# Will this change to a Trainium2 kernel pass its check?

The kernel runs 4 model parts in a row (eva02, gmlpl, whispd, pythia410) on the 8 cores of one Trainium2 chip. It is written with Tile and Bass and kept as a source tree under src/, which a build step joins into one file. The check builds it, runs it in the instruction-level simulator with the race detector on, and compares the outputs with a reference. The source before the change passes.

## The change

~~~diff
--- a/src/common/constants.py
+++ b/src/common/constants.py
@@ -10,9 +10,9 @@
         self.power = zone.take("power", [128, 1], F32)
         self.ones = zone.take("ones_row", [1, 128], BF16)
         self.prime = zone.take("prime", [1, 1], F32)
-        self.many = zone.take("ones_rows", [32, 128], BF16)
-        self.even = zone.take("even", [32, 16], BF16)
-        self.odd = zone.take("odd", [1, 16], BF16)
+        self.many = zone.take("ones_rows", [48, 128], BF16)
+        self.even = zone.take("even", [48, 16], BF16)
+        self.odd = zone.take("odd", [48, 16], BF16)
         nc.gpsimd.memset(self.ident32[:], 1.0)
         nc.gpsimd.affine_select(out=self.ident32[:], in_=self.ident32[:], pattern=[[-1, 128]], compare_op=Alu.is_equal, fill=0.0, base=0, channel_multiplier=1)
         nc.vector.tensor_copy(self.ident[:], self.ident32[:])
--- a/src/common/own.py
+++ b/src/common/own.py
@@ -18,7 +18,7 @@
 def add_rows(env, s, k, ps, land, n, a, picks=None):
     for b in range(n):
         for h in range(2):
-            mm = env.nc.tensor.matmul(ps[h], lhsT=picks[:, b, :] if picks else pick(k, n, b, a), rhs=land[:, b, ps.cols(h)], start=False, stop=b == n - 1)
+            mm = env.nc.tensor.matmul(ps[h], lhsT=picks[:, b, :] if picks is not None else pick(k, n, b, a), rhs=land[:, b, ps.cols(h)], start=False, stop=b == n - 1)
     return [s.pe(mm)] * 2
 def sum_rows(env, s, k, ps, land, n, a, seeds):
     seed_rows(env, s, ps, seeds)
--- a/src/eva02/ffn.py
+++ b/src/eva02/ffn.py
@@ -1,8 +1,6 @@
 from concourse.mybir import AluOpType as Alu
 from concourse.mybir import ActivationFunctionType as Act
-from src.common import shared_stats
 from src.common.section import wait
-from src.common.warm import BANK, prime
 from src.eva02 import config as c
 class Gate:
     def __init__(self, env, s, p, k, w, pair_of, free=None):
@@ -50,29 +48,6 @@
         return self.statistics(i, self.product(i, silu))
     def activate(self, i):
         return self.multiply(i, self.silu(i))
-class LastSlot:
-    def __init__(self, env, p, k, w, pair):
-        self.env, self.p, self.k, self.w, self.pair, self.i = env, p, k, w, pair, w.n - 1
-    def start(self, s):
-        self.gate = Gate(self.env, s, self.p, self.k, self.w, {self.i: self.pair})
-        self.gate.biases()
-        for kt in range(c.KT):
-            self.gate.block(kt)
-        prime(self.env, s, self.k, Act.Silu)
-        s.keep([self.gate.done[self.i], self.gate.silu(self.i)], self.env.arena.pairs[self.pair])
-    def multiply(self, s):
-        self.gate.s = s
-        self.made = self.gate.multiply(self.i, None)
-        return self.made
-    def turn_out(self, s):
-        t = s.used[BANK] = shared_stats.turn_out(self.env, s, self.k, self.w.hst, self.w.st_rows, BANK, self.made, s.used.get(BANK))
-        s.keep(t, *self.env.arena.homes([BANK]))
-def normalize(env, s, w, mv_ready):
-    wait(env.nc.vector, mv_ready)
-    for i in range(w.n):
-        t = s.dve(env.nc.vector.tensor_scalar(out=w.hid[:, i, :], in0=w.hid[:, i, :], scalar1=w.mv[:, i, 0:1], scalar2=w.mv[:, i, 1:2], op0=Alu.subtract, op1=Alu.mult))
-    s.keep(t, w.mv, w.hid)
-    return t
 def turn_hidden(env, s, p, k, w, i, bank, ready, on_act):
     nc, cols = env.nc, slice(i * 128, (i + 1) * 128)
     ps = env.arena.bank16(bank, c.FFK * 128, c.FFW).rearrange("p (j n) -> p j n", j=c.FFK)
--- a/src/eva02/own.py
+++ b/src/eva02/own.py
@@ -33,27 +33,28 @@
 def low(env, s, w):
     t = s.pool(env.nc.gpsimd.tensor_tensor(out=w.xo[:], in0=w.x1[:], in1=high(w.x1), op=Alu.subtract))
     s.keep(t, w.x1, w.xo)
-def scale(env, s, p, k, w, bank):
-    nc, n = env.nc, w.own
-    mean, r, shift = (w.mv[:, i:i + 1] for i in range(3))
-    t = power(env, s, r, c.EPS, k.power[:n], s.dve(nc.vector.bn_aggr(out=w.mv[:, 0:2], in_=w.st_own[:])))
+def scale(env, s, p, k, w, bank, slots):
+    nc, rows = env.nc, slice(16 * slots.start, 16 * slots.stop)
+    n = rows.stop - rows.start
+    mean, r, shift = (w.mv[rows, i:i + 1] for i in range(3))
+    t = power(env, s, r, c.EPS, k.power[rows], s.dve(nc.vector.bn_aggr(out=w.mv[rows, 0:2], in_=w.st_own[rows])))
     s.keep(t, w.st_own, k.power)
     wait(nc.vector, t)
-    s.dve(nc.vector.tensor_scalar(out=w.diag[:, 0, :], in0=k.ident[:n, :n], scalar1=r, scalar2=None, op0=Alu.mult))
+    s.dve(nc.vector.tensor_scalar(out=w.diag[rows, 0, :n], in0=k.ident[rows, rows], scalar1=r, scalar2=None, op0=Alu.mult))
     wait(nc.vector, s.dve(nc.vector.tensor_scalar(out=shift, in0=mean, scalar1=r, scalar2=-1.0, op0=Alu.mult, op1=Alu.mult)))
-    t = s.dve(nc.vector.tensor_scalar(out=w.diag[:, 1, :], in0=k.ident[:n, :n], scalar1=shift, scalar2=None, op0=Alu.mult))
+    t = s.dve(nc.vector.tensor_scalar(out=w.diag[rows, 1, :n], in0=k.ident[rows, rows], scalar1=shift, scalar2=None, op0=Alu.mult))
     s.keep(t, w.mv)
-    rows, lin = env.arena.bank(bank, n), env.arena.bank(bank, 64 + n, 16)[:, 64:]
+    spread, lin = env.arena.bank(bank, n), env.arena.bank(bank, 64 + n, 16)[:, 64:]
     wait(nc.tensor, t, s.used.get(bank))
-    nc.tensor.matmul(rows, lhsT=k.many[:n, :], rhs=w.diag[:, 0, :], start=True, stop=True)
-    nc.tensor.matmul(lin, lhsT=k.even[:n, :], rhs=w.diag[:, 1, :], start=True, stop=False)
-    t = s.pe(nc.tensor.matmul(lin, lhsT=k.odd[:], rhs=k.ones[:, :n], start=False, stop=True))
-    s.keep(t, w.diag, k.many, k.even, k.odd, k.ones)
+    nc.tensor.matmul(spread, lhsT=k.many[rows, :], rhs=w.diag[rows, 0, :n], start=True, stop=True)
+    nc.tensor.matmul(lin, lhsT=k.even[rows, :], rhs=w.diag[rows, 1, :n], start=True, stop=False)
+    t = s.pe(nc.tensor.matmul(lin, lhsT=k.odd[rows, :], rhs=k.ident[rows, rows], start=False, stop=True))
+    s.keep(t, w.diag, k.many, k.even, k.odd, k.ident)
     wait(nc.vector, t)
-    for b in range(w.n):
-        s.dve(nc.vector.tensor_tensor(out=w.pick[:, b, :], in0=pick(k, w.n, b), in1=rows, op=Alu.mult))
-    t = s.used[bank] = s.dve(nc.vector.tensor_copy(w.lin[:], lin))
-    s.keep(t, w.pick, w.lin, k.picks[16][0], *env.arena.homes([bank]))
+    for i, b in enumerate(slots):
+        s.dve(nc.vector.tensor_tensor(out=w.pick[:, b, :n], in0=pick(k, len(slots), i), in1=spread, op=Alu.mult))
+    t = s.used[bank] = s.dve(nc.vector.tensor_copy(w.lin[:, rows], lin))
+    s.keep(t, w.pick, w.lin, k.ident, k.picks[16][0], *env.arena.homes([bank]))
 def gain_and_bias(env, s, p, k, banks, free):
     nc, a = env.nc, env.arena
     wait(nc.vector, free)
@@ -72,17 +73,15 @@
     s.keep(u, p.gbrow)
 def seed_ffn(env, s, p, k, w, pair, whole):
     eye = k.ident[:32, :32]
-    seeds = [(k.ones[:, :32], p.brow[1])]
+    seeds = [(k.ones[:, :32], p.brow[1]), (w.lin[:, :32], p.gb)] + [(eye, high(w.x1)), (eye, w.xo)] * whole
+    t = seed_rows(env, s, Halves(env.arena, pair, 32, 512), seeds)
+    s.keep(t, p.brow[1], w.lin, p.gb, k.ones, env.arena.pairs[pair])
     if whole:
-        seeds += [(eye, high(w.x1)), (eye, w.xo), (w.lin[:], p.gb)]
-    t = seed_rows(env, s, Halves(env.arena, pair, 32, 512), seeds)
-    s.keep(t, p.brow[1], k.ones, env.arena.pairs[pair])
-    if whole:
-        s.keep(t, w.x1, w.xo, w.lin, p.gb, k.ident)
+        s.keep(t, w.x1, w.xo, k.ident)
 def sum_ffn(env, s, k, w, pair):
-    ps, picks = Halves(env.arena, pair, 32, 512), getattr(w, "pick", None)
-    ticks = add_rows(env, s, k, ps, w.land, 2, 16, picks)
-    s.keep(ticks[-1], w.land, picks or k.picks[16][0])
+    ps = Halves(env.arena, pair, 32, 512)
+    ticks = add_rows(env, s, k, ps, w.land, 2, 16, w.pick)
+    s.keep(ticks[-1], w.land, w.pick)
     return ps, ticks
 def add_residual(env, s, w, ps, ticks, rows=slice(0, 32)):
     for h in range(2):
@@ -92,9 +91,9 @@
     return t
 def rest(env, s, p, k, w, pair):
     ps = Halves(env.arena, pair, 16, 512)
-    seed_rows(env, s, ps, [(k.ones[:, :16], p.brow[1])])
-    ticks = add_rows(env, s, k, ps, w.land[:, 2:3, :], 1, 16)
-    s.keep(ticks[-1], w.land, k.picks[16][0], p.brow[1], k.ones)
+    seed_rows(env, s, ps, [(k.ones[:, :16], p.brow[1]), (w.lin[:, 32:48], p.gb)])
+    ticks = add_rows(env, s, k, ps, w.land[:, 2:3, :], 1, 16, w.pick[:, 2:3, :16])
+    s.keep(ticks[-1], w.land, w.pick, w.lin, p.gb, p.brow[1], k.ones)
     add_residual(env, s, w, ps, ticks, slice(32, 48))
 def copy_out(env, s, w, ps, ready, pair):
     for h in range(2):
--- a/src/eva02/pieces.py
+++ b/src/eva02/pieces.py
@@ -1,28 +1,56 @@
+from concourse.mybir import AluOpType as Alu
 from concourse.mybir import ActivationFunctionType as Act
 from src.common.section import wait
 from src.eva02 import config as c
 class Pieces:
     def __init__(self, env, p, k, w):
-        self.env, self.nc, self.p, self.k, self.w = env, env.nc, p, k, w
+        self.env, self.nc, self.p, self.k, self.w, self.last = env, env.nc, p, k, w, w.n - 1
     def down(self, fill):
         for j in range(c.FFK):
-            fill.add(lambda s, bank, j=j: self.turn_hidden(s, bank, j))
-        for i in range(self.w.n - 1):
+            fill.add(lambda s, bank, j=j: self.turn_hidden(s, bank, (j,), range(self.last)))
+        for i in range(self.last):
             for h in range(2):
                 fill.add(lambda s, bank, i=i, h=h: self.down_half(s, bank, i, h), needs=i + h == 0)
     def rest(self, fill):
+        for g in range(2):
+            fill.add(lambda s, bank, g=g: self.gate_half(s, bank, g))
+        fill.add(lambda s, bank: self.turn_hidden(s, bank, range(c.FFK), (self.last,)), needs=True)
         for h in range(2):
-            fill.add(lambda s, bank, h=h: self.down_half(s, bank, self.w.n - 1, h))
-    def turn_hidden(self, s, bank, j):
-        nc, p, w = self.nc, self.p, self.w
-        ps = self.env.arena.bank16(bank, w.n * 128, c.FFW)
-        for i in range(w.n):
-            tr = nc.tensor.transpose(ps[:, i * 128:(i + 1) * 128], w.hid[:, i, j * c.FFW:(j + 1) * c.FFW], self.k.ident[:])
+            fill.add(lambda s, bank, h=h: self.down_half(s, bank, self.last, h), needs=h == 0)
+    def gate_half(self, s, bank, g):
+        nc, p, w, i = self.nc, self.p, self.w, self.last
+        ps = self.env.arena.bank(bank, c.FF)
+        nc.tensor.matmul(ps, lhsT=self.k.ones[:], rhs=p.bgu[:, g, :], start=True, stop=False)
+        for kt in range(c.KT):
+            mm = nc.tensor.matmul(ps, lhsT=w.ht[:, kt, i * 128:(i + 1) * 128], rhs=p.wgu[:, kt, g, :], start=False, stop=kt == c.KT - 1)
+        t = s.pe(mm)
+        s.keep(t, w.ht, p.wgu, p.bgu, self.k.ones)
+        yield
+        silu = p.silu[0]
+        if g == 0:
+            wait(nc.scalar, t)
+            u = self.made = s.act(nc.scalar.activation(out=silu[:], in_=ps, func=Act.Silu))
+            self.section = s
+            s.keep(u, silu)
+            return u
+        wait(nc.vector, t, self.made if s is self.section else None)
+        u = s.dve(nc.vector.tensor_tensor(out=w.hid[:, i, :], in0=ps, in1=silu[:], op=Alu.mult))
+        wait(nc.vector, u)
+        v = s.dve(nc.vector.bn_stats(out=w.hst[:, i, :], in_=w.hid[:, i, :]))
+        s.keep(v, w.hid, w.hst, silu)
+        return v
+    def turn_hidden(self, s, bank, blocks, slots):
+        nc, p, w, n = self.nc, self.p, self.w, len(slots) * 128
+        ps = self.env.arena.bank16(bank, len(blocks) * n, c.FFW).rearrange("p (j n) -> p j n", n=n)
+        for at, j in enumerate(blocks):
+            for b, i in enumerate(slots):
+                tr = nc.tensor.transpose(ps[:, at, b * 128:(b + 1) * 128], w.hid[:, i, j * c.FFW:(j + 1) * c.FFW], self.k.ident[:])
         t = s.pe(tr)
+        s.keep(t, w.hid, self.k.ident)
         yield
         wait(nc.scalar, t)
-        u = s.act(nc.scalar.activation(out=w.hidt[:, j, :], in_=ps, func=Act.Identity, scale=p.cols2("g_hid", j), bias=p.cols2("b_hid", j)))
-        s.keep(t, w.hid, self.k.ident)
+        for at, j in enumerate(blocks):
+            u = s.act(nc.scalar.activation(out=w.hidt[:, j, slots[0] * 128:slots[0] * 128 + n], in_=ps[:, at, :], func=Act.Identity, scale=p.cols2("g_hid", j)))
         s.keep(u, w.hidt, p.cols2.cols)
         return u
     def down_half(self, s, bank, i, h):
--- a/src/eva02/plan.py
+++ b/src/eva02/plan.py
@@ -1,7 +1,6 @@
 from src.common.arena import F32
 from src.common.columns import Columns
 from src.common.norm import NormBuffers, STATS
-from src.common.shared_stats import landing
 from src.eva02 import config as c
 class Plan:
     def __init__(self, env, k):
@@ -66,16 +65,11 @@
         self.ln = NormBuffers(zone, f"e_ln2_{w}", own, c.D, k.power)
         self.hid = t(f"e_hid_{w}", [128, n, c.FF])
         self.hst = t(f"e_hst_{w}", [128, n, STATS], F32)
-        if w == "a":
-            self.st_own = t("e_st_own", [own, 8, STATS], F32)
-            self.mv = t("e_mv_a", [own, 3], F32)
-            self.diag = t("e_diag", [own, 2, own])
-            self.pick = t("e_pick", [128, n, own])
-            self.lin = t("e_lin", [16, own])
-        else:
-            self.st_rows = t(f"e_str_{w}", [n * STATS, 128], F32)
-            self.st_all = landing(zone, f"e_sta_{w}", n)
-            self.mv = t(f"e_mv_{w}", [128, n, 2], F32)
+        self.st_own = t(f"e_st_own_{w}", [own, 8, STATS], F32)
+        self.mv = t(f"e_mv_{w}", [own, 3], F32)
+        self.diag = t(f"e_diag_{w}", [own, 2, 32])
+        self.pick = t(f"e_pick_{w}", [128, n, 32])
+        self.lin = t(f"e_lin_{w}", [16, own])
         self.hidt = t(f"e_hidt_{w}", [c.FFW, c.FFK, n * 128])
         self.out = env.arena["link"].take(f"e_out_{w}", [own, c.D])
 
--- a/src/eva02/steps.py
+++ b/src/eva02/steps.py
@@ -1,5 +1,4 @@
 from concourse.mybir import ActivationFunctionType as Act
-from src.common import shared_stats
 from src.common.rows import turn_slots
 from src.common.section import Section, wait
 from src.common.warm import prime, warm
@@ -93,10 +92,6 @@
 def gate(env, k, p, wave, slots, pair_of):
     with Section(env, f"eva_gate_{wave}") as s:
         gate_slots(env, s, k, p, p.w[wave], slots, pair_of)
-def gate_last(env, last):
-    with Section(env, "eva_gate_last") as s:
-        last.start(s)
-        env.rank_on(env.nc.vector)
 def gate_and_down(env, k, p, pair):
     w, wb, pairs = p.w["a"], p.w["b"], env.arena.pairs
     with Section(env, "eva_gate_a") as s:
@@ -117,21 +112,13 @@
             ffn.down_slot(env, s, p, w, i, i, turned[i], hid[i])
         s.keep(own.sum_attention(env, s, k, wb, pair), pairs[pair])
         own.gain_and_bias(env, s, p, k, (6, 7), turned)
-def scale(env, k, p):
-    with Section(env, "eva_scale") as s:
-        env.fill.put(s, 1)
-        own.scale(env, s, p, k, p.w["a"], 6)
+def scale(env, k, p, wave, slots, bank, pieces=0):
+    with Section(env, f"eva_scale_{wave}") as s:
+        env.fill.put(s, pieces)
+        own.scale(env, s, p, k, p.w[wave], bank, slots)
 def seeds(env, k, p, pair):
     with Section(env, "eva_seeds") as s:
         own.seed_ffn(env, s, p, k, p.w["a"], pair, True)
-def collect_hidden(env, k, p, wave):
-    w = p.w[wave]
-    with Section(env, f"eva_norm_{wave}") as s:
-        done, mv = shared_stats.collect(env, s, k, w.st_all, w.mv, w.n, 6, c.EPS)
-        s.keep(done, env.arena.pairs[3])
-        s.keep(mv, w.mv)
-        env.fill.put(s, 1)
-        warm(env, s, k, 2)
 def finish(env, k, p, wave, pair, norm, idle=0):
     w = p.w[wave]
     with Section(env, f"eva_out_{wave}") as s:
--- a/src/gmlpl/steps.py
+++ b/src/gmlpl/steps.py
@@ -5,20 +5,15 @@
 from src.common.warm import prime, warm
 from src.gmlpl import config as c
 from src.gmlpl import output, project, spatial
-def project_in(env, k, p, wave, last):
+def project_in(env, k, p, wave):
     w, pairs = p.w[wave], env.arena.pairs
     with Section(env, f"gmlp_in_{wave}") as s:
         prime(env, s, k, Act.Gelu_apprx_tanh)
         v = project.GateHalf(env, s, p, k, w)
-        env.fill.put(s, 1)
-        used = last.multiply(s)
-        def ahead():
-            v.biases()
-            last.turn_out(s)
-        ready = turn_slots(env, s, k, w.rows, w.ht, (4, 5, 6), p.cols, "g_a", "b_a", (1, 3, 5), v.block, extra=ahead)
+        ready = turn_slots(env, s, k, w.rows, w.ht, (4, 5, 6), p.cols, "g_a", "b_a", (1, 3, 5), v.block, extra=v.biases)
         s.keep(ready, p.cols.cols)
         st = v.activate()
-        spatial.turn_positions(env, s, p, k, (2, 3, 4, 5), [ready, used])
+        spatial.turn_positions(env, s, p, k, (2, 3, 4, 5), ready)
         t = shared_stats.turn_out(env, s, k, w.vst, w.st_rows, 6, st, ready)
         s.keep(t, pairs[3])
 def project_main(env, k, p, wave):
@@ -31,15 +26,12 @@
         done, mv = shared_stats.collect(env, s, k, w.st_all, w.mv, w.n, 6, c.EPS)
         s.keep(done, env.arena.pairs[3])
         spatial.norm_gate(env, s, p, w, mv)
-def mix(env, k, p, between):
+def mix(env, k, p):
     w, pairs = p.w["a"], env.arena.pairs
     with Section(env, "gmlp_mix_a") as s:
         ps_done, mv = shared_stats.collect(env, s, k, w.st_all, w.mv, w.n, 6, c.EPS)
         s.keep(ps_done, pairs[3])
-        done = between(s)
-        warm(env, s, k, 3)
-        wait(env.nc.tensor, done)
-        env.fill.put(s, 3, (7, 3, 2))
+        env.fill.put(s, 5, (7, 3, 2))
         warm(env, s, k, 1)
         normed = spatial.norm_gate(env, s, p, w, mv)
         mixed = spatial.mix(env, s, p, k, w, (4, 5, 6), normed, ps_done)
--- a/src/schedule.py
+++ b/src/schedule.py
@@ -10,7 +10,6 @@
 from src.eva02 import load as eload
 from src.eva02 import steps as eva
 from src.eva02.attention import Pipeline
-from src.eva02.ffn import LastSlot, normalize
 from src.eva02.pieces import Pieces as EvaPieces
 from src.eva02.plan import Plan as EvaPlan
 from src.gmlpl import config as gc
@@ -34,6 +33,7 @@
 ZONES = (("const", 1792), ("front", 43520), ("main", 22528), ("wave_a", 33920), ("wave_b", 44288), ("side", 58496), ("link", 8192))
 ORDERED = {mybir.EngineType.PE, mybir.EngineType.Activation, mybir.EngineType.DVE, mybir.EngineType.Pool}
 TO_DRAM = "R (b a) d -> S b (R a) d"
+STATS_TO_OWNERS = "R (S a) b s -> S (b a) R s"
 def program(env, k, stream, e, g, w, q):
     ea, eb, ga, gb = e.w["a"], e.w["b"], g.w["a"], g.w["b"]
     pipe = Pipeline(env, e, k, 2)
@@ -65,7 +65,7 @@
         m.scatter(eb.part[:], a=16)
     with meet(env, "a", ea.st_own[:], ea.land[:]) as m:
         eva.gate_and_down(env, k, e, 2)
-        m.scatter(ea.hst[:], "R (S a) b s -> S (b a) R s", a=16)
+        m.scatter(ea.hst[:], STATS_TO_OWNERS, a=16)
         m.scatter(ea.part[:], a=16)
     eva.low(env, e, "a")
     with meet(env, "b", e.gb[:], eb.rows[0][:]) as m:
@@ -73,7 +73,7 @@
         eva.own_norm(env, k, e, "b", 2)
         m.gather(eb.xn[0][:], SPREAD, a=16)
     env.fill.urge(g.cols.piece(env, k.ident))
-    eva.scale(env, k, e)
+    eva.scale(env, k, e, "a", range(2), 6, pieces=1)
     eva.pieces(env, k, 2, (7, 0))
     eva.seeds(env, k, e, 1)
     gload.wout(env, g, stream, after=ea.land)
@@ -84,27 +84,25 @@
     with meet(env, "b", env.y0[0:2]) as m:
         m.gather(ea.out[:], TO_DRAM, a=16)
     eva.gate(env, k, e, "b", [0], (0, 2))
-    last = LastSlot(env, e, k, eb, 1)
-    with meet(env, "a", eb.st_all[:], ga.st_all[:]) as m:
-        eva.gate(env, k, e, "b", [1], (0, 2))
-        eva.gate_last(env, last)
-        gmlp.project_in(env, k, g, "a", last)
-        m.gather(eb.st_rows[:], stats_of(eb.st_all))
+    with meet(env, "a", ga.st_all[:]) as m:
+        gmlp.project_in(env, k, g, "a")
         m.gather(ga.st_rows[:], stats_of(ga.st_all))
     wenter.residual_rows(env, w)
     wload.output_weights(env, w, stream, "o", after=ga.st_all)
     pload.down(env, q, stream, 0)
     gmlp.project_main(env, k, g, "a")
-    eva.collect_hidden(env, k, e, "b")
+    eva.gate(env, k, e, "b", [1], (0, 0))
     down = EvaPieces(env, e, k, eb)
     down.down(env.fill)
-    with meet(env, "a", w.land[:, 0, :], ga.land[:], w.xb[:], env.y1[0:2], eb.land[:, 0:2, :], w.mg[:]) as m:
-        gmlp.mix(env, k, g, lambda s: normalize(env, s, eb, None))
+    with meet(env, "a", eb.st_own[0:32], w.land[:, 0, :], ga.land[:], w.xb[:], env.y1[0:2], eb.land[:, 0:2, :], w.mg[:]) as m:
+        m.scatter(eb.hst[:, 0:2, :], STATS_TO_OWNERS, a=16)
+        gmlp.mix(env, k, g)
         m.scatter(g.part3[:], whisp.TO_OWNERS, a=wc.OWN)
         gmlp.partials(env, k, g)
         m.scatter(ga.part[:], a=16)
         whisp.enter_rows(env, k, w, g.bout, 1)
         m.gather(w.y1[:], whisp.TO_ALL)
+        eva.scale(env, k, e, "b", range(2), 6)
         eva.pieces(env, k, 2, (7, 5))
         gmlp.finish(env, k, g, "a", ea.out, 1)
         m.gather(ga.out[:], TO_DRAM, a=16)
@@ -115,14 +113,16 @@
         pload.keys(env, q, stream, pcache.CHUNKS[:3], after=w.xn)
         m.gather(w.mix[:], STATS)
     down.rest(env.fill)
-    enter = Enter(env, g, k, gb)
-    with meet(env, "a", gb.rows[0][:], w.pays[:]) as m:
+    with meet(env, "a", gb.rows[0][:], w.pays[:], eb.st_own[32:48]) as m:
         norm = OwnNorm(env, gb)
         eva.finish(env, k, e, "b", 2, norm)
         whisp.cross_enter(env, k, w, lambda s: norm.apply(s, eb.out, None))
         m.gather(gb.xn[0][:], SPREAD, a=16)
         whisp.cross_attend(env, k, w)
         m.scatter(w.pay[:], "R (S a) n -> S a R n", a=wc.OWN)
+        eva.pieces(env, k, len(env.fill.left), (7, 6))
+        m.scatter(eb.hst[:, 2:3, :], STATS_TO_OWNERS, a=16)
+    enter = Enter(env, g, k, gb)
     wload.output_weights(env, w, stream, "co", after=w.mixt)
     pload.keys(env, q, stream, pcache.CHUNKS[3:])
     pload.down(env, q, stream, 1)
@@ -148,6 +148,7 @@
         m.gather(w.y2own[:], whisp.TO_ALL)
     pload.values(env, q, stream, 0, after=w.y)
     with meet(env, "b", env.y0[2:5]) as m:
+        eva.scale(env, k, e, "b", range(2, 3), 6)
         eva.finish_rest(env, k, e, 1)
         m.gather(eb.out[:], TO_DRAM, a=16)
     pcache.tables(env, q)
~~~

## Review

The diff moves the wave b scale of eva02 to owner rows and changes constants, own.py, pieces.py, plan.py and steps.py. The schedule itself comes first: in what order do the calls of eva.scale, eva.pieces and finish stand, and what are the zone sizes?

~~~text
$ cat -n src/schedule.py | sed -n '25,104p'
25	from src.pythia410 import load as pload
26	from src.pythia410 import steps as pythia
27	from src.pythia410.plan import Plan as PythiaPlan
28	from src.whispd import config as wc
29	from src.whispd import enter as wenter
30	from src.whispd import load as wload
31	from src.whispd import steps as whisp
32	from src.whispd.plan import Plan as WhispPlan
33	from src.whispd.source import Source
34	ZONES = (("const", 1792), ("front", 43520), ("main", 22528), ("wave_a", 33920), ("wave_b", 44288), ("side", 58496), ("link", 8192))
35	ORDERED = {mybir.EngineType.PE, mybir.EngineType.Activation, mybir.EngineType.DVE, mybir.EngineType.Pool}
36	TO_DRAM = "R (b a) d -> S b (R a) d"
37	def program(env, k, stream, e, g, w, q):
38	    ea, eb, ga, gb = e.w["a"], e.w["b"], g.w["a"], g.w["b"]
39	    pipe = Pipeline(env, e, k, 2)
40	    e.cols2.clear(env)
41	    w.cols.clear(env)
42	    eload.first(env, e, stream)
43	    wload.mask(env, w)
44	    wload.small(env, w, stream, e.cols2.loads())
45	    wload.source(env, w, stream)
46	    eload.second(env, e, stream)
47	    eva.project(env, k, e, pipe)
48	    Source(env, w, k, env.fill)
49	    eload.third(env, e, stream)
50	    wload.ffn_weights(env, w, stream)
51	    with meet(env, "a", ea.land[:]) as m:
52	        eva.attend(env, pipe, 4, turn_over=(e.cols2, w.cols))
53	        m.scatter(ea.part[:], a=16)
54	    gload.win(env, g, stream, after=ea.land)
55	    k.select(env)
56	    with meet(env, "a", *[r[:] for r in ea.rows]) as m:
57	        eva.attend(env, pipe, 3)
58	        eva.own_rows(env, k, e, pipe)
59	        for part in ea.xn:
60	            m.gather(part[:], SPREAD, a=16)
61	    gload.rows(env, g, stream, after=ea.rows[-1])
62	    wload.attention_weights(env, w, stream)
63	    with meet(env, "b", eb.land[:]) as m:
64	        eva.attend(env, pipe)
65	        m.scatter(eb.part[:], a=16)
66	    with meet(env, "a", ea.st_own[:], ea.land[:]) as m:
67	        eva.gate_and_down(env, k, e, 2)
68	        m.scatter(ea.hst[:], "R (S a) b s -> S (b a) R s", a=16)
69	        m.scatter(ea.part[:], a=16)
70	    eva.low(env, e, "a")
71	    with meet(env, "b", e.gb[:], eb.rows[0][:]) as m:
72	        m.gather(e.gbrow[:], whisp.TO_ALL)
73	        eva.own_norm(env, k, e, "b", 2)
74	        m.gather(eb.xn[0][:], SPREAD, a=16)
75	    env.fill.urge(g.cols.piece(env, k.ident))
76	    eva.scale(env, k, e)
77	    eva.pieces(env, k, 2, (7, 0))
78	    eva.seeds(env, k, e, 1)
79	    gload.wout(env, g, stream, after=ea.land)
80	    with meet(env, "a", *[r[:] for r in ga.rows]) as m:
81	        eva.finish(env, k, e, "a", 1, OwnNorm(env, ga))
82	        for part in ga.xn:
83	            m.gather(part[:], SPREAD, a=16)
84	    with meet(env, "b", env.y0[0:2]) as m:
85	        m.gather(ea.out[:], TO_DRAM, a=16)
86	    eva.gate(env, k, e, "b", [0], (0, 2))
87	    last = LastSlot(env, e, k, eb, 1)
88	    with meet(env, "a", eb.st_all[:], ga.st_all[:]) as m:
89	        eva.gate(env, k, e, "b", [1], (0, 2))
90	        eva.gate_last(env, last)
91	        gmlp.project_in(env, k, g, "a", last)
92	        m.gather(eb.st_rows[:], stats_of(eb.st_all))
93	        m.gather(ga.st_rows[:], stats_of(ga.st_all))
94	    wenter.residual_rows(env, w)
95	    wload.output_weights(env, w, stream, "o", after=ga.st_all)
96	    pload.down(env, q, stream, 0)
97	    gmlp.project_main(env, k, g, "a")
98	    eva.collect_hidden(env, k, e, "b")
99	    down = EvaPieces(env, e, k, eb)
100	    down.down(env.fill)
101	    with meet(env, "a", w.land[:, 0, :], ga.land[:], w.xb[:], env.y1[0:2], eb.land[:, 0:2, :], w.mg[:]) as m:
102	        gmlp.mix(env, k, g, lambda s: normalize(env, s, eb, None))
103	        m.scatter(g.part3[:], whisp.TO_OWNERS, a=wc.OWN)
104	        gmlp.partials(env, k, g)
~~~

Lines 76 to 104 show the old order: scale, pieces and seeds, then LastSlot and collect_hidden for wave b, and ZONES at line 34 gives const 1792, wave_b 44288. What follows in program, and which steps stand between the meets that now carry eb.st_own and eva.scale?

~~~text
$ cat -n src/schedule.py | sed -n '104,183p'
104	        gmlp.partials(env, k, g)
105	        m.scatter(ga.part[:], a=16)
106	        whisp.enter_rows(env, k, w, g.bout, 1)
107	        m.gather(w.y1[:], whisp.TO_ALL)
108	        eva.pieces(env, k, 2, (7, 5))
109	        gmlp.finish(env, k, g, "a", ea.out, 1)
110	        m.gather(ga.out[:], TO_DRAM, a=16)
111	        whisp.self_norm(env, k, w)
112	        m.scatter(eb.part[:, 0:2, :], a=16)
113	        whisp.self_attend(env, k, w)
114	        eva.store(env, ea)
115	        pload.keys(env, q, stream, pcache.CHUNKS[:3], after=w.xn)
116	        m.gather(w.mix[:], STATS)
117	    down.rest(env.fill)
118	    enter = Enter(env, g, k, gb)
119	    with meet(env, "a", gb.rows[0][:], w.pays[:]) as m:
120	        norm = OwnNorm(env, gb)
121	        eva.finish(env, k, e, "b", 2, norm)
122	        whisp.cross_enter(env, k, w, lambda s: norm.apply(s, eb.out, None))
123	        m.gather(gb.xn[0][:], SPREAD, a=16)
124	        whisp.cross_attend(env, k, w)
125	        m.scatter(w.pay[:], "R (S a) n -> S a R n", a=wc.OWN)
126	    wload.output_weights(env, w, stream, "co", after=w.mixt)
127	    pload.keys(env, q, stream, pcache.CHUNKS[3:])
128	    pload.down(env, q, stream, 1)
129	    pload.attention_weights(env, q, stream, after=w.pays)
130	    with meet(env, "a", w.xn[:]) as m:
131	        whisp.join(env, k, w, enter)
132	        m.gather(w.xn2[:], whisp.TO_ALL)
133	    pload.up(env, q, stream, after=w.xn)
134	    pload.values(env, q, stream, 1)
135	    pload.bias_rows(env, q, stream)
136	    gmlp.store(env, ga)
137	    eva.columns(env, k, q.cols)
138	    pythia.turn_keys(env, k, q, pcache.CHUNKS[:3], warmers=3)
139	    with meet(env, "a", gb.st_all[:], w.land[:, 0, :], eb.land[:, 2:3, :], w.y[:]) as m:
140	        m.gather(gb.st_rows[:], stats_of(gb.st_all))
141	        whisp.feed_forward(env, k, w, lambda s: pcache.clear(env, s, q))
142	        m.scatter(w.pd[:], whisp.TO_OWNERS, a=wc.OWN)
143	        m.scatter(eb.part[:, 2:3, :], a=16)
144	        whisp.seed_finish(env, k, w)
145	        gmlp.norm_gate(env, k, g, "b")
146	        pythia.turn_keys(env, k, q, pcache.CHUNKS[3:], (4, 5), (0, 1, 2))
147	        whisp.finish(env, k, w)
148	        m.gather(w.y2own[:], whisp.TO_ALL)
149	    pload.values(env, q, stream, 0, after=w.y)
150	    with meet(env, "b", env.y0[2:5]) as m:
151	        eva.finish_rest(env, k, e, 1)
152	        m.gather(eb.out[:], TO_DRAM, a=16)
153	    pcache.tables(env, q)
154	    GmlpPieces(env, g, k, gb).output(env.fill)
155	    eva.pieces(env, k, 3)
156	    with meet(env, "a", gb.land[:], q.land[:, 0, :], env.y1[2:4], q.y[:]) as m:
157	        pythia.tokens(env, k, q, w.y)
158	        eva.pieces(env, k, len(env.fill.left))
159	        m.scatter(gb.part[:], a=16)
160	        whisp.store(env, w)
161	        eva.store(env, eb)
162	        pythia.attend(env, k, q, lambda s: own_rows(env, s, g, k, gb, eb.out, 1))
163	        m.scatter(q.part[:], whisp.TO_OWNERS, a=pc.OWN)
164	        m.gather(gb.out[:], TO_DRAM, a=16)
165	        pythia.finish(env, k, q)
166	        m.gather(q.yown[:], whisp.TO_ALL)
167	    gmlp.store(env, gb)
168	    pythia.store(env, q)
169	def run(tc, ins, outs):
170	    env = Env(tc, ins, outs, ZONES)
171	    nc = env.nc
172	    env.y0 = nc.dram_tensor("y0_all", [ec.SLOTS, 128, ec.D], dt.bfloat16, addr_space="Shared")
173	    env.y1 = nc.dram_tensor("y1_all", [gc.TILES, 128, gc.D], dt.bfloat16, addr_space="Shared")
174	    with tc.manual_schedule(engines=ORDERED):
175	        k = Constants(env, env.arena["const"])
176	        stream, env.fill = Stream(env), Fill(env)
177	        e, g = EvaPlan(env, k), GmlpPlan(env, k)
178	        env.block_diagonal = env.arena["wave_a"].end - 9216
179	        w = WhispPlan(env, k)
180	        q = PythiaPlan(env, k)
181	        program(env, k, stream, e, g, w, q)
~~~

The diff replaces e_st_own, e_mv, e_diag, e_pick and e_lin in the wave class of src/eva02/plan.py, near line 66. What other tiles lie in these zones, in which zones are they taken, and what sizes do gb, bgu and silu have?

~~~text
$ cat -n src/eva02/plan.py | sed -n '1,80p'
1	from src.common.arena import F32
2	from src.common.columns import Columns
3	from src.common.norm import NormBuffers, STATS
4	from src.common.shared_stats import landing
5	from src.eva02 import config as c
6	class Plan:
7	    def __init__(self, env, k):
8	        a, s = env.arena, env.src
9	        t = a["front"].take
10	        self.x = [t(f"e_x{i}", [128, c.D]) for i in range(c.SLOTS)]
11	        self.xn = [t(f"e_xn{i}", [128, c.D]) for i in range(c.SLOTS)]
12	        self.ht = t("e_ht", [128, c.KT, c.TOKENS])
13	        self.wk, self.wq, self.wv = (t(f"e_w{n}", [128, c.KT, c.COLS]) for n in "kqv")
14	        self.cs = t("e_cs", [128, 2, c.SLOTS, 32])
15	        self.csx = t("e_csx", [128, 2, c.SLOTS, 128])
16	        self.ga16 = t("e_ga16", [128, 2, c.KT])
17	        self.ga = t("e_ga", [128, 2, c.KT], F32)
18	        self.raw = t("e_rawk", [128, c.TOKENS])
19	        self.ln1 = [NormBuffers(a["front"], f"e_ln1_{i}", 128, c.D, k.power) for i in range(c.SLOTS)]
20	        self.turnsin = [t("e_turnsin0", [128, c.TOKENS])]
21	        a["front"].rewind()
22	        self.wgu = t("e_wgu", [128, c.KT, 2, c.FF])
23	        self.wdown = t("e_wdown", [c.FFW, c.FFK, c.D])
24	        t = a["main"].take
25	        self.brow = [None, t("e_brow1", [1, c.D])]
26	        self.bgu = t("e_bgu", [1, 2, c.FF])
27	        self.silu = [t(f"e_silu{i}", [128, c.FF]) for i in range(2)]
28	        vec = [(n, s("eva02_" + n), 128) for n in ("g_m", "b_m")] + [(n, s("eva02_" + n), c.FFW) for n in ("g_hid", "b_hid")]
29	        self.cols2 = Columns(env, a["main"], "e2", 6, vec)
30	        env.main_free = a["main"].at
31	        self.brow[0] = t("e_brow0", [1, c.D])
32	        self.cos = t("e_cos", [128, c.TOKENS])
33	        self.sin = t("e_sin", [128, c.TOKENS])
34	        self.rot = t("e_rot", [128, 128])
35	        self.turnsin.append(t("e_turnsin1", [128, 384]))
36	        self.bq8 = t("e_bq8", [128, 1], F32)
37	        self.kk = t("e_kk", [128, c.TOKENS])
38	        self.v = t("e_v", [128, c.SLOTS, c.COLS])
39	        self.neg = [t(f"e_neg{i}", [128, 1], F32) for i in range(2)]
40	        self.sum = [t(f"e_sum{i}", [128, 1], F32) for i in range(2)]
41	        self.p = [t(f"e_p{i}", [128, c.TOKENS]) for i in range(2)]
42	        self.pt = [t(f"e_pt{i}", [128, c.TOKENS]) for i in range(2)]
43	        self.wo = t("e_wo", [128, c.D])
44	        env.eva_part_end = {}
45	        self.w = {w: Wave(env, a["wave_" + w], k, w) for w in c.WAVES}
46	        self.gbcol = t("e_gbcol", [c.FFW, c.FFK, 2])
47	        self.gbrow = a["wave_a"].take("e_gbrow", [2, c.D])
48	        self.gb = a["wave_a"].take("e_gb", [16, c.D])
49	        self.cols = Columns(env, a["main"], "e", 6, [(n, s("eva02_" + n), 128) for n in ("b_q", "b_k", "b_v")])
50	class Wave:
51	    def __init__(self, env, zone, k, w):
52	        t, n, own = zone.take, len(c.WAVES[w]), c.own_rows(w)
53	        self.name, self.slots, self.own, self.n = w, c.WAVES[w], own, n
54	        self.land = t(f"e_land_{w}", [128, n, c.D])
55	        parts, width = range(c.PARTS[w]), c.D // c.PARTS[w]
56	        self.rows = [t(f"e_rows{i}_{w}", [128, n, width]) for i in parts]
57	        self.ht = t(f"e_ht2_{w}", [128, c.KT, n * 128])
58	        self.part = t(f"e_part_{w}", [128, n, c.D])
59	        env.eva_part_end[w] = zone.at
60	        self.raw = t(f"e_raw_{w}", [128, n * 128])
61	        self.q = t(f"e_q_{w}", [128, n * 128])
62	        self.mixt = t(f"e_mixt_{w}", [128, n * 128])
63	        self.xo = t(f"e_xo_{w}", [own, c.D])
64	        self.x1 = t(f"e_x1_{w}", [own, c.D], F32)
65	        self.xn = [t(f"e_xn2{i}_{w}", [own, width]) for i in parts]
66	        self.ln = NormBuffers(zone, f"e_ln2_{w}", own, c.D, k.power)
67	        self.hid = t(f"e_hid_{w}", [128, n, c.FF])
68	        self.hst = t(f"e_hst_{w}", [128, n, STATS], F32)
69	        if w == "a":
70	            self.st_own = t("e_st_own", [own, 8, STATS], F32)
71	            self.mv = t("e_mv_a", [own, 3], F32)
72	            self.diag = t("e_diag", [own, 2, own])
73	            self.pick = t("e_pick", [128, n, own])
74	            self.lin = t("e_lin", [16, own])
75	        else:
76	            self.st_rows = t(f"e_str_{w}", [n * STATS, 128], F32)
77	            self.st_all = landing(zone, f"e_sta_{w}", n)
78	            self.mv = t(f"e_mv_{w}", [128, n, 2], F32)
79	        self.hidt = t(f"e_hidt_{w}", [c.FFW, c.FFK, n * 128])
80	        self.out = env.arena["link"].take(f"e_out_{w}", [own, c.D])
~~~

Line 48 of src/eva02/plan.py places e_gb in zone wave_a behind the tiles of eva02 wave a, and the diff now reads it in rest, run by finish_rest at schedule line 151. Hazards: e_gb reused early, wave_b layout, const size, partition bases, banks, fill order, meet order. PythiaPlan is built last at schedule line 180: which tiles does it put in which zones?

~~~text
$ cat -n src/pythia410/plan.py | sed -n '1,70p'
1	from src.common.arena import F32
2	from src.common.columns import Columns
3	from src.common.norm import NormBuffers
4	from src.pythia410 import config as c
5	class Plan:
6	    def __init__(self, env, k):
7	        a, s = env.arena, env.src
8	        zone = a["wave_a"]
9	        zone.rewind()
10	        self.kt = zone.take("p_kt", [128, c.B, c.KEYS])
11	        self.kc = [zone.take(f"p_kc{i}", [128, c.CHUNK, c.COLS]) for i in range(c.B // c.CHUNK)]
12	        assert zone.at <= env.block_diagonal
13	        zone.rewind(env.block_diagonal)
14	        self.qd = zone.take("p_qd", [128, c.B, 2 * c.B])
15	        a["front"].rewind()
16	        self.vc = [a["front"].take(f"p_vc{i}", [128, n, c.COLS]) for i, n in enumerate(c.SPLIT)]
17	        self.wdown = [None, a["front"].take("p_wdown1", [128, c.FK, c.D // 2])]
18	        assert a["front"].at <= env.gmlp_weights
19	        a["front"].rewind(env.gmlp_positions[0])
20	        self.wdown[0] = a["front"].take("p_wdown0", [128, c.FK, c.D // 2])
21	        assert a["front"].at <= env.gmlp_positions[1]
22	        zone = a["side"]
23	        zone.rewind()
24	        t = zone.take
25	        self.wqkv = t("p_wqkv", [128, c.KT, 3, c.COLS])
26	        self.wo = t("p_wo", [128, c.D])
27	        self.bqkv = t("p_bqkv", [1, 3, c.COLS])
28	        self.cs = t("p_cs", [c.B, 2, c.ROT])
29	        self.tab = t("p_tab", [c.B, 2, 4, c.ROT])
30	        self.ha = t("p_ha", [128, c.KT, c.B])
31	        self.hm = t("p_hm", [128, c.KT, c.B])
32	        vec = [(n, s("pythia410_" + n), 128) for n in ("g_a", "b_a", "g_m", "b_m", "b_up")]
33	        self.cols = Columns(env, zone, "p", 6, vec)
34	        assert zone.at <= env.whisp_kept
35	        zone.rewind(env.whisp_source[0])
36	        self.brow = [t(f"p_brow{i}", [1, c.D]) for i in range(2)]
37	        assert zone.at <= env.whisp_source[1]
38	        zone.rewind(env.whisp_outputs)
39	        self.wup = t("p_wup", [128, c.KT, c.FF])
40	        self.hid = t("p_hid", [128, c.FK, c.B])
41	        zone = a["main"]
42	        zone.rewind(env.main_free)
43	        t = zone.take
44	        self.part = t("p_part", [c.B, c.D])
45	        self.land = t("p_land", [c.B, 1, c.D])
46	        assert zone.at <= env.whisp_y[0]
47	        zone.rewind(env.whisp_y[1])
48	        self.x = t("p_x", [c.B, c.D])
49	        self.xn = t("p_xn", [c.B, c.D])
50	        self.ln = NormBuffers(zone, "p_ln", c.B, c.D, k.power)
51	        self.rt = t("p_rt", [c.B, 4, 4, c.ROT], F32)
52	        self.qkv = t("p_qkv", [c.B, 3, c.COLS])
53	        self.vt = t("p_vt", [128, c.B])
54	        self.neg = t("p_neg", [2 * c.B, 1], F32)
55	        self.sum = t("p_sum", [2 * c.B, 1], F32)
56	        self.p = t("p_p", [2 * c.B, c.KEYS])
57	        self.pt = t("p_pt", [128, 2 * c.B])
58	        self.pn = t("p_pn", [1, 2 * c.B])
59	        self.new = t("p_new", [128, c.B], F32)
60	        self.mixt = t("p_mixt", [128, c.B])
61	        self.yown = t("p_yown", [c.OWN, c.D])
62	        self.y = t("p_y", [c.B, c.D])
~~~

The e_gb tile sits in wave_a, whose users decide how long it stays intact. Which plans take from wave_a or wave_b, rewind it or jump to an offset, and what are the config sizes D, FF, COLS, OWN behind them?

~~~text
$ grep -rnE 'wave_a|rewind|\.at\b|block_diagonal|part_end|main_free|^(D|FF|FFW|FFK|SLOTS|COLS|KT|OWN|WAVES|PARTS|TOKENS|STATS|T|H|TILES) ?=|def own_rows|_free' src
src/gmlpl/config.py:2:D = 768
src/gmlpl/config.py:3:KT = D // 128
src/gmlpl/config.py:7:TILES = 4
src/gmlpl/config.py:8:TOKENS = 128 * TILES
src/gmlpl/config.py:10:WAVES = {"a": (0, 1), "b": (2, 3)}
src/gmlpl/config.py:11:OWN = 32
src/gmlpl/config.py:12:PARTS = {"a": 2, "b": 1}
src/gmlpl/output.py:22:def own_rows(env, s, p, k, w, x, pair):
src/gmlpl/plan.py:11:        env.gmlp_weights = a["front"].at
src/gmlpl/plan.py:14:        at = a["front"].at
src/gmlpl/plan.py:16:        env.gmlp_positions = at, a["front"].at
src/gmlpl/plan.py:30:            a["wave_" + w].rewind()
src/gmlpl/plan.py:31:        self.w = {w: Wave(env, a["wave_" + w], k, w, env.eva_part_end[w]) for w in c.WAVES}
src/gmlpl/plan.py:32:        self.part3 = a["wave_a"].take("g_part3", [96, c.D])
src/gmlpl/plan.py:50:        zone.rewind(max(zone.at, clear))
src/schedule.py:34:ZONES = (("const", 1792), ("front", 43520), ("main", 22528), ("wave_a", 33920), ("wave_b", 44288), ("side", 58496), ("link", 8192))
src/schedule.py:178:        env.block_diagonal = env.arena["wave_a"].end - 9216
src/common/norm.py:4:STATS = 6
src/common/arena.py:9:        self.nc, self.name, self.start, self.end, self.at, self.high = nc, name, start, end, start, start
src/common/arena.py:15:        assert self.at + size <= self.end, f"zone {self.name}: {name} needs {size} bytes, {self.end - self.at} left"
src/common/arena.py:16:        tensor = self.nc.alloc_sbuf_tensor_at(name, list(shape), dtype, offset=self.at)
src/common/arena.py:17:        self.at += size
src/common/arena.py:18:        self.high = max(self.high, self.at)
src/common/arena.py:20:    def rewind(self, to=None):
src/common/arena.py:21:        self.at = self.start if to is None else to
src/common/exchange.py:5:STATS = "R p f -> S p R f"
src/whispd/config.py:3:D = 768
src/whispd/config.py:4:KT = D // 128
src/whispd/config.py:5:T = 96
src/whispd/config.py:7:OWN = 12
src/whispd/config.py:10:COLS = HEADS * HD
src/whispd/config.py:14:FF = 384
src/whispd/plan.py:11:        env.whisp_kept = a["side"].at
src/whispd/plan.py:15:        at = a["side"].at
src/whispd/plan.py:18:        env.whisp_source = at, a["side"].at
src/whispd/plan.py:23:        at = a["side"].at
src/whispd/plan.py:26:        a["side"].rewind(at)
src/whispd/plan.py:29:        at = env.whisp_outputs = a["side"].at
src/whispd/plan.py:32:        end = a["side"].at
src/whispd/plan.py:33:        a["side"].rewind(at)
(94 lines in all)
~~~

Pythia rewinds wave_a, places p_kt and p_kc from its start and p_qd [128, B, 2*B] at block_diagonal, which schedule line 178 sets to wave_a end minus 9216. The grep shows src/gmlpl/plan.py rewinding both waves too at lines 30 to 50. Which gmlp tiles could reach e_gb?

~~~text
$ cat -n src/gmlpl/plan.py | sed -n '6,80p'
6	from src.gmlpl import config as c
7	class Plan:
8	    def __init__(self, env, k):
9	        a, s = env.arena, env.src
10	        t = a["front"].take
11	        env.gmlp_weights = a["front"].at
12	        self.win = t("g_win", [128, c.KT, 2, c.CH])
13	        self.wout = t("g_wout", [128, c.CK, c.D])
14	        at = a["front"].at
15	        self.wpos = t("g_wpos", [128, c.TILES, c.TOKENS])
16	        env.gmlp_positions = at, a["front"].at
17	        self.wt = t("g_wt", [128, c.TILES, c.TOKENS])
18	        self.gs = t("g_gs", [128, c.CH])
19	        self.bs = t("g_bs", [128, c.CH])
20	        self.v = [t(f"g_v{i}", [128, c.CH]) for i in range(c.TILES)]
21	        t = a["link"].take
22	        self.bv = t("g_bv", [1, c.CH])
23	        self.bpos = t("g_bpos", [1, c.TOKENS])
24	        self.bout = t("g_bout", [1, c.D])
25	        me = env.rank_on(env.nc.sync)
26	        vec = [(n, s("gmlpl_" + n + "0"), 128) for n in ("g_a", "b_a")]
27	        vec += [("b_u", env.ins["gmlpl_b_in0"][bass.ds(me * c.CH, c.CH)], 128)]
28	        self.cols = Columns(env, a["link"], "g", 6, vec)
29	        for w in c.WAVES:
30	            a["wave_" + w].rewind()
31	        self.w = {w: Wave(env, a["wave_" + w], k, w, env.eva_part_end[w]) for w in c.WAVES}
32	        self.part3 = a["wave_a"].take("g_part3", [96, c.D])
33	class Wave:
34	    def __init__(self, env, zone, k, w, clear):
35	        t, n = zone.take, len(c.WAVES[w])
36	        self.name, self.tiles, self.n = w, c.WAVES[w], n
37	        self.tokens = slice(self.tiles[0] * 128, self.tiles[-1] * 128 + 128)
38	        parts, width = range(c.PARTS[w]), c.D // c.PARTS[w]
39	        self.xn = [t(f"g_xn{i}_{w}", [c.OWN, width]) for i in parts]
40	        self.part = t(f"g_part_{w}", [128, n, c.D])
41	        self.out = t(f"g_out_{w}", [c.OWN, c.D])
42	        self.ln = NormBuffers(zone, f"g_ln_{w}", c.OWN, c.D, k.power)
43	        self.rows = [t(f"g_rows{i}_{w}", [128, n, width]) for i in parts]
44	        self.ht = t(f"g_ht_{w}", [128, c.KT, n * 128])
45	        self.land = t(f"g_land_{w}", [128, n, c.D])
46	        self.u = t(f"g_u_{w}", [128, c.CK, n * 128])
47	        self.vst = t(f"g_vst_{w}", [128, n, STATS], F32)
48	        self.st_rows = t(f"g_str_{w}", [n * STATS, 128], F32)
49	        self.st_all = landing(zone, f"g_sta_{w}", n)
50	        zone.rewind(max(zone.at, clear))
51	        self.mv = t(f"g_mv_{w}", [128, n, 2], F32)
~~~

Sizes are still missing: the earlier grep printed constants of gmlpl and whispd but cut off those of eva02 and pythia410. What are B, KEYS, D, FF, SLOTS, WAVES and PARTS, and which lines of src write or clear q.qd?

~~~text
$ grep -rnE '(eva02|pythia410)/config.py|^(B|KEYS|CHUNK|FFW|FFK|SLOTS|PARTS|WAVES|KT|COLS|FF|D) =|def own_rows|def clear|\bqd\b|\.gb\b|self\.(power|gamma|st|mv|stats|junk) = .*take|size =' src
src/gmlpl/config.py:2:D = 768
src/gmlpl/config.py:3:KT = D // 128
src/gmlpl/config.py:10:WAVES = {"a": (0, 1), "b": (2, 3)}
src/gmlpl/config.py:12:PARTS = {"a": 2, "b": 1}
src/gmlpl/output.py:22:def own_rows(env, s, p, k, w, x, pair):
src/schedule.py:71:    with meet(env, "b", e.gb[:], eb.rows[0][:]) as m:
src/common/norm.py:15:        self.st = zone.take(f"{name}_st", [rows, parts, STATS], F32)
src/common/norm.py:16:        self.mv = zone.take(f"{name}_mv", [rows, 2], F32)
src/common/arena.py:11:        size = WIDTH[dtype]
src/common/arena.py:14:        size = (size + 31) // 32 * 32
src/common/constants.py:10:        self.power = zone.take("power", [128, 1], F32)
src/common/columns.py:14:    def clear(self, env):
src/whispd/config.py:3:D = 768
src/whispd/config.py:4:KT = D // 128
src/whispd/config.py:10:COLS = HEADS * HD
src/whispd/config.py:14:FF = 384
src/whispd/enter.py:8:def own_rows(env, s, p, k, bias, pair):
src/pythia410/config.py:2:D = 1024
src/pythia410/config.py:3:KT = D // 128
src/pythia410/config.py:4:B = 48
src/pythia410/config.py:7:COLS = 128
src/pythia410/config.py:9:KEYS = PAST + 1
src/pythia410/config.py:10:FF = 512
src/pythia410/config.py:14:CHUNK = 8
src/pythia410/plan.py:14:        self.qd = zone.take("p_qd", [128, c.B, 2 * c.B])
src/pythia410/attention.py:13:    flat, step = p.qd[:].rearrange("p b n -> p (b n)"), 2 * c.B + 1
src/pythia410/attention.py:22:    s.keep(u, p.qd, p.kt)
src/pythia410/attention.py:29:        mm = nc.tensor.matmul(ps, lhsT=p.qd[:, b, :], rhs=p.kt[:, b, :], start=b == 0, stop=b == c.B - 1)
src/pythia410/attention.py:31:    s.keep(t, p.qd, p.kt)
src/pythia410/cache.py:25:def clear(env, s, p):
src/pythia410/cache.py:26:    s.keep(s.dve(env.nc.vector.memset(p.qd[:], 0.0)), p.qd)
src/eva02/config.py:2:SLOTS = len(ORDER)
src/eva02/config.py:4:D = 1024
src/eva02/config.py:5:KT = D // 128
src/eva02/config.py:8:COLS = HEADS * HD
src/eva02/config.py:9:FF = 336
src/eva02/config.py:12:PARTS = {"a": 2, "b": 1}
src/eva02/config.py:13:WAVES = {"a": (0, 1), "b": (2, 3, 4)}
src/eva02/config.py:22:def own_rows(wave):
src/eva02/plan.py:48:        self.gb = a["wave_a"].take("e_gb", [16, c.D])
(43 lines in all)
~~~

src/pythia410/cache.py lines 25-26 memset the whole of p.qd; with B 48 it takes 48*96*2=9216 bytes, so it fills wave_a to its end. e_gb seems to lie inside. Which mechanism in section.py could order or refuse such an overlap?

~~~text
$ cat -n src/common/section.py | sed -n '1,80p'
1	from collections import namedtuple
2	Tick = namedtuple("Tick", "line n")
3	class Line:
4	    def __init__(self, tc, name, step=1):
5	        self.sem, self.step, self.n = tc.alloc_semaphore(name), step, 0
6	    def mark(self, inst):
7	        inst.then_inc(self.sem, self.step)
8	        self.n += self.step
9	        return Tick(self, self.n)
10	    @property
11	    def now(self):
12	        return Tick(self, self.n)
13	def flat(ticks):
14	    for t in ticks:
15	        if isinstance(t, (list, tuple)) and not isinstance(t, Tick):
16	            yield from flat(t)
17	        elif t is not None:
18	            yield t
19	def wait(engine, *ticks):
20	    top = {}
21	    for t in flat(ticks):
22	        if t.n > top.get(t.line, 0):
23	            top[t.line] = t.n
24	    for line, n in top.items():
25	        engine.wait_ge(line.sem, n)
26	class Section:
27	    def __init__(self, env, name):
28	        self.env, self.name, self.done = env, name, {}
29	        self.lines, self.kept, self.used, self.primed = env.lines, {}, {}, None
30	    def __enter__(self):
31	        for line in self.lines.values():
32	            line.n = 0
33	        self.guard = self.env.tc.tile_critical(name=self.name, done=self.done)
34	        self.guard.__enter__()
35	        return self
36	    def __exit__(self, *error):
37	        if error[0] is None:
38	            self.env.fill.settle(self)
39	            for (_, line), (ap, n) in self.kept.items():
40	                self.done.setdefault((line.sem, n), []).append(ap)
41	            for line in self.lines.values():
42	                if line.n:
43	                    self.done.setdefault((line.sem, line.n), [])
44	        return self.guard.__exit__(*error)
45	    def pe(self, inst):
46	        return self.lines["pe"].mark(inst)
47	    def act(self, inst):
48	        return self.lines["act"].mark(inst)
49	    def dve(self, inst):
50	        return self.lines["dve"].mark(inst)
51	    def pool(self, inst):
52	        return self.lines["pool"].mark(inst)
53	    def now(self, name):
54	        return self.lines[name].now
55	    def keep(self, ticks, *tensors):
56	        for tick in flat([ticks]):
57	            for tensor in tensors:
58	                key = tensor.name, tick.line
59	                if tick.n > self.kept.get(key, (None, 0))[1]:
60	                    self.kept[key] = tensor[:], tick.n
~~~

The overlap counts if the memset of p.qd comes ahead of the read. In which places of src do feed_forward with its callback and finish_rest stand, what are the FFK and FFW sizes, and how are even, odd and many of constants.py filled?

~~~text
$ grep -rnE 'def feed_forward|clear\(s\)|cleared|def finish_rest|own\.rest|def seeds|own\.seed_ffn|own\.sum_ffn|self\.(many|even|odd)|k\.(many|even|odd)\b|^FF[WK]|parts =|len\(WAVES|a\["wave_|arena\["wave_|def clear|clear\(|NormBuffers' src
src/gmlpl/plan.py:4:from src.common.norm import NormBuffers, STATS
src/gmlpl/plan.py:30:            a["wave_" + w].rewind()
src/gmlpl/plan.py:31:        self.w = {w: Wave(env, a["wave_" + w], k, w, env.eva_part_end[w]) for w in c.WAVES}
src/gmlpl/plan.py:32:        self.part3 = a["wave_a"].take("g_part3", [96, c.D])
src/gmlpl/plan.py:42:        self.ln = NormBuffers(zone, f"g_ln_{w}", c.OWN, c.D, k.power)
src/schedule.py:40:    e.cols2.clear(env)
src/schedule.py:41:    w.cols.clear(env)
src/schedule.py:117:    down.rest(env.fill)
src/schedule.py:141:        whisp.feed_forward(env, k, w, lambda s: pcache.clear(env, s, q))
src/schedule.py:178:        env.block_diagonal = env.arena["wave_a"].end - 9216
src/common/norm.py:6:    parts = -(-n // most)
src/common/norm.py:10:class NormBuffers:
src/common/constants.py:13:        self.many = zone.take("ones_rows", [32, 128], BF16)
src/common/constants.py:14:        self.even = zone.take("even", [32, 16], BF16)
src/common/constants.py:15:        self.odd = zone.take("odd", [1, 16], BF16)
src/common/constants.py:21:        nc.vector.memset(self.many[:], 1.0)
src/common/constants.py:22:        for tile, first in ((self.even, 0), (self.odd, 1)):
src/common/columns.py:14:    def clear(self, env):
src/whispd/plan.py:3:from src.common.norm import NormBuffers
src/whispd/plan.py:65:        self.ln = [NormBuffers(zone, f"w_ln{i}", n, c.D, k.power) for i, n in enumerate((c.T, c.T, c.OWN))]
src/whispd/plan.py:79:        zone = env.arena["wave_a"]
src/whispd/steps.py:76:def feed_forward(env, k, p, beside):
src/pythia410/plan.py:3:from src.common.norm import NormBuffers
src/pythia410/plan.py:8:        zone = a["wave_a"]
src/pythia410/plan.py:50:        self.ln = NormBuffers(zone, "p_ln", c.B, c.D, k.power)
src/pythia410/cache.py:25:def clear(env, s, p):
src/eva02/config.py:10:FFK, FFW = 3, 112
src/eva02/config.py:23:    return 16 * len(WAVES[wave])
src/eva02/plan.py:3:from src.common.norm import NormBuffers, STATS
src/eva02/plan.py:19:        self.ln1 = [NormBuffers(a["front"], f"e_ln1_{i}", 128, c.D, k.power) for i in range(c.SLOTS)]
src/eva02/plan.py:45:        self.w = {w: Wave(env, a["wave_" + w], k, w) for w in c.WAVES}
src/eva02/plan.py:47:        self.gbrow = a["wave_a"].take("e_gbrow", [2, c.D])
src/eva02/plan.py:48:        self.gb = a["wave_a"].take("e_gb", [16, c.D])
src/eva02/plan.py:66:        self.ln = NormBuffers(zone, f"e_ln2_{w}", own, c.D, k.power)
src/eva02/steps.py:124:def seeds(env, k, p, pair):
src/eva02/steps.py:126:        own.seed_ffn(env, s, p, k, p.w["a"], pair, True)
src/eva02/steps.py:140:            ps, ticks = own.sum_ffn(env, s, k, w, pair)
src/eva02/steps.py:144:            own.seed_ffn(env, s, p, k, w, pair, False)
src/eva02/steps.py:145:            ps, ticks = own.sum_ffn(env, s, k, w, pair)
src/eva02/steps.py:148:def finish_rest(env, k, p, pair):
(45 lines in all)
~~~

Section.keep at lines 55-60 only records tiles and ticks. even and odd are filled through constants.py line 22, and FFK is 3, FFW 112. Does feed_forward at src/whispd/steps.py line 76 call beside, the p.qd memset, unconditionally and inside a section of its own?

~~~text
$ cat -n src/whispd/steps.py | sed -n '74,108p'
74	        s.keep(t, p.xn2)
75	        s.keep(low, a.pairs[0])
76	def feed_forward(env, k, p, beside):
77	    with Section(env, "whisp_ffn") as s:
78	        ready = turn(env, s, p, k, p.xn, p.ht, (4, 6), "g_m", "b_m", None)
79	        beside(s)
80	        warm(env, s, k, 3)
81	        s.keep(s.now("pe"), p.xn)
82	        prime(env, s, k, Act.Gelu_apprx_tanh)
83	        hid = ffn.up(env, s, p, (0, 1, 2), ready)
84	        warm(env, s, k, 2)
85	        ffn.down_partial(env, s, p, 2, hid, ready)
86	        s.keep(hid, env.arena.pairs[0], env.arena.pairs[1])
87	def seed_finish(env, k, p):
88	    with Section(env, "whisp_seed") as s:
89	        eye = k.ident[:c.OWN, :c.OWN]
90	        t = seed_rows(env, s, Halves(env.arena, 0, c.OWN, 384), [(k.ones[:, :c.OWN], p.brow[2]), (eye, p.oh), (eye, p.ol)])
91	        s.keep(t, p.oh, p.ol, p.brow[2], k.ident, k.ones, env.arena.pairs[0])
92	def finish(env, k, p):
93	    with Section(env, "whisp_out") as s:
94	        ps = Halves(env.arena, 0, c.OWN, 384)
95	        warm(env, s, k, 4)
96	        ticks = add_rows(env, s, k, ps, p.land, 1, c.OWN)
97	        s.keep(ticks[-1], p.land, k.picks[c.OWN][0])
98	        copy_halves(env, s, ps, ticks, p.y2own)
99	def store(env, p):
100	    env.nc.sync.dma_start(out=env.outs[2][:, :], in_=p.y[:])
~~~

The callback line decides whether the memset runs before finish_rest. The other side is the reader: what do finish and finish_rest in src/eva02/steps.py do, and what does gate for wave b need?

~~~text
$ cat -n src/eva02/steps.py | sed -n '76,155p'
76	def low(env, p, wave):
77	    with Section(env, f"eva_low_{wave}") as s:
78	        own.low(env, s, p.w[wave])
79	def gate_slots(env, s, k, p, w, slots, pair_of=(0, 1, 0)):
80	    pairs = env.arena.pairs
81	    prime(env, s, k, Act.Silu)
82	    g = ffn.Gate(env, s, p, k, w, {i: pair_of[i] for i in slots})
83	    if 0 in slots:
84	        ready = turn_slots(env, s, k, w.rows, w.ht, (4, 5, 6), p.cols2, "g_m", "b_m", (1, 3, 5), g.block, extra=g.biases)
85	        s.keep(ready[-3:], pairs[2], pairs[3])
86	        s.keep(ready, p.cols2.cols)
87	    else:
88	        g.biases()
89	        for kt in range(c.KT):
90	            g.block(kt)
91	    for i in slots:
92	        g.activate(i)
93	def gate(env, k, p, wave, slots, pair_of):
94	    with Section(env, f"eva_gate_{wave}") as s:
95	        gate_slots(env, s, k, p, p.w[wave], slots, pair_of)
96	def gate_last(env, last):
97	    with Section(env, "eva_gate_last") as s:
98	        last.start(s)
99	        env.rank_on(env.nc.vector)
100	def gate_and_down(env, k, p, pair):
101	    w, wb, pairs = p.w["a"], p.w["b"], env.arena.pairs
102	    with Section(env, "eva_gate_a") as s:
103	        prime(env, s, k, Act.Silu)
104	        g = ffn.Gate(env, s, p, k, w, {0: 0, 1: 1})
105	        ready = turn_slots(env, s, k, w.rows, w.ht, (4, 5, 6), p.cols2, "g_m", "b_m", (1, 3, 5), g.block, extra=g.biases)
106	        s.keep(ready[-3:], pairs[2], pairs[3])
107	        s.keep(ready, p.cols2.cols)
108	        s.used[6] = ready
109	        own.seed_attention(env, s, p, k, wb, pair, ready)
110	        silu = [g.silu(i) for i in range(2)]
111	        hid, turned = [], []
112	        for i in range(2):
113	            hid.append(g.product(i, silu[i]))
114	            turned.append(ffn.turn_hidden(env, s, p, k, w, i, (6, 7)[i], hid[i], on_act=i == 1))
115	        for i in range(2):
116	            g.statistics(i, hid[i])
117	            ffn.down_slot(env, s, p, w, i, i, turned[i], hid[i])
118	        s.keep(own.sum_attention(env, s, k, wb, pair), pairs[pair])
119	        own.gain_and_bias(env, s, p, k, (6, 7), turned)
120	def scale(env, k, p):
121	    with Section(env, "eva_scale") as s:
122	        env.fill.put(s, 1)
123	        own.scale(env, s, p, k, p.w["a"], 6)
124	def seeds(env, k, p, pair):
125	    with Section(env, "eva_seeds") as s:
126	        own.seed_ffn(env, s, p, k, p.w["a"], pair, True)
127	def collect_hidden(env, k, p, wave):
128	    w = p.w[wave]
129	    with Section(env, f"eva_norm_{wave}") as s:
130	        done, mv = shared_stats.collect(env, s, k, w.st_all, w.mv, w.n, 6, c.EPS)
131	        s.keep(done, env.arena.pairs[3])
132	        s.keep(mv, w.mv)
133	        env.fill.put(s, 1)
134	        warm(env, s, k, 2)
135	def finish(env, k, p, wave, pair, norm, idle=0):
136	    w = p.w[wave]
137	    with Section(env, f"eva_out_{wave}") as s:
138	        warm(env, s, k, idle)
139	        if wave == "a":
140	            ps, ticks = own.sum_ffn(env, s, k, w, pair)
141	            done = own.copy_out(env, s, w, ps, norm.stats(s, ps, ticks, env.arena.pairs[pair]), pair)
142	            norm.apply(s, w.out, done)
143	        else:
144	            own.seed_ffn(env, s, p, k, w, pair, False)
145	            ps, ticks = own.sum_ffn(env, s, k, w, pair)
146	            done = own.add_residual(env, s, w, ps, ticks)
147	            norm.stats(s, [w.out[:, ps.cols(h)] for h in range(2)], [done, None], w.out)
148	def finish_rest(env, k, p, pair):
149	    with Section(env, "eva_out_rest") as s:
150	        own.rest(env, s, p, k, p.w["b"], pair)
151	def store(env, w):
152	    for i in w.slots:
153	        t = c.ORDER[i]
154	        for cols in (slice(0, 512), slice(512, 1024)):
155	            env.nc.sync.dma_start(out=env.outs[0][t * 128:(t + 1) * 128, cols], in_=env.y0[i][:, cols])
~~~

The grep pointed to src/whispd/plan.py line 79, a further taker of wave_a, and norm.py fixes the size of e_ln2_a that enters the offset of e_gb. Where in wave_a do the whispd tiles lie, and can they reach e_gb before the pythia tile does?

~~~text
$ cat -n src/whispd/plan.py | sed -n '58,110p'
58	        self.xn2 = t("w_xn2", [c.OWN, c.D])
59	        at = zone.at
60	        self.y = t("w_y", [c.T, c.D])
61	        env.whisp_y = at, zone.at
62	        zone.rewind(at)
63	        self.xb = t("w_xb", [c.T, c.D])
64	        self.xn = t("w_xn", [c.T, c.D])
65	        self.ln = [NormBuffers(zone, f"w_ln{i}", n, c.D, k.power) for i, n in enumerate((c.T, c.T, c.OWN))]
66	        self.ht = t("w_ht", [128, c.KT, c.T])
67	        self.q = [t(f"w_q{g}", [n, c.T]) for g, (_, n) in enumerate(c.GROUPS)]
68	        self.kt = [t(f"w_kt{g}", [n, c.T]) for g, (_, n) in enumerate(c.GROUPS)]
69	        self.v = t("w_v", [c.T, c.COLS])
70	        self.neg = t("w_neg", [c.T, c.HEADS], F32)
71	        self.sum = t("w_sum", [c.T, c.HEADS], F32)
72	        self.p = t("w_p", [c.HALF, c.HEADS, c.T])
73	        self.pt = t("w_pt", [c.T, c.HEADS, c.HALF])
74	        self.mixt = t("w_mixt", [128, c.KT, c.T])
75	        self.cmixt = t("w_cmixt", [128, c.KT, c.OWN])
76	        self.oh = t("w_oh", [c.OWN, c.D])
77	        self.ol = t("w_ol", [c.OWN, c.D])
78	        self.fm = t("w_fm", [c.OWN, 4, 24], F32)
79	        zone = env.arena["wave_a"]
80	        t, start = zone.take, env.block_diagonal
81	        zone.rewind(start)
82	        self.mg = t("w_mg", [c.HALF, 8, c.COLS])
83	        zone.rewind(start)
84	        self.cp = [t(f"w_cp{h}", [c.T, c.SRC]) for h in range(3)]
85	        self.cpt = [t(f"w_cpt{h}", [128, c.ST, c.T]) for h in range(2)]
86	        zone.rewind(start)
87	        self.share = t("w_share", [c.OWN, 24, c.OWN])
88	        zone.rewind(start)
~~~

The listing of src/whispd/steps.py shows the section whisp_ffn calling beside(s) at line 79 without condition, so p_qd is cleared before finish_rest at schedule line 151. Whispd tiles also start at block_diagonal, though their sizes were not all read. The fill order, the new meets' order and the partition slices were not fully read. What does the check report?

## Verdict

1. The change defers the hidden norm's bias of eva02 wave b from pieces.py to owner rows: seed_ffn and rest now multiply w.lin by p.gb. Before, p.gb served only the wave a seeds at schedule line 78.
2. e_gb is taken from wave_a (src/eva02/plan.py line 48). The tiles ahead of it, e_land_a to e_xn2 of wave a, take 4096+4096+4096+4096+3*512+2048+4096+2048 = 26112 bytes, so it starts beyond 26112 and must end by 33920.
3. PythiaPlan places p_qd at end minus 9216, offset 24704 (schedule line 178), with 48*96*2 = 9216 bytes. It covers e_gb entirely.
4. feed_forward (schedule line 141) calls beside at src/whispd/steps.py line 79; cache.py line 26 memsets p_qd. finish_rest reads e_gb later, at line 151. Section.keep only records tiles, and nothing restores e_gb. This read likely fails.
5. Whispd tiles w_mg and w_cp0 also start at 24704; w_cp1, w_cp2 and the two w_cpt tiles follow behind w_cp0. Their reach, and thus the wave b seed at line 121, stays open; likely the same fault earlier.
6. Capacity: const grows by no bytes per partition for the three row tiles. The wave_b tiles come to about 40224 bytes of 44288, so memory likely suffices.
7. Bank reuse in gate_half, the fill order and the order of the new meets were not settled and stay open. The overlap weighs most: e_gb's bytes belong to another tensor when read.

Forecast: bad read.

## The check

~~~text
tile_stack_eva02_gmlpl_whispd_pythia410.py: 50 modules, 2845 lines
E   concourse.bass_interp.WorkerFailure: Worker process crashed during simulation: 1 (exit code 1), 2 (exit code 1), 3 (exit code 1), 4 (exit code 1), 5 (exit code 1), 6 (exit code 1), 7 (exit code 1), 8 (exit code 1)
E   Worker 1 raised RuntimeError: Attempt to read data for sbuf tensor timed_kernel/e_gb_225 (id: 122) accessed memory that's potentially conflicting with
E     - timed_kernel/p_qd_343 (debug: Some(OpDebugInfo(OpDebugInfoData { op_name: None, tensorizer_id: None, filename: Some("tile_stack_eva02_gmlpl_whispd_pythia410.py"), lineno: Some(106), bass_funcname: Some("common_arena__Zone.take"), kernel_name: Some("test_tile_stack_eva02_gmlpl_whispd_pythia410:timed_kernel"), 
E    [len(self.mem_ids) = 273]
E   caused by RuntimeError: in instruction I-3217: OpDebugInfo(OpDebugInfoData { op_name: None, tensorizer_id: None, filename: Some("tile_stack_eva02_gmlpl_whispd_pythia410.py"), lineno: Some(821), bass_funcname: Some("common_own__seed_rows"), kernel_name: Some("test_tile_stack_eva02_gmlpl_whispd_pythia410:timed_kernel"), 
E   (The other workers' errors are in this exception's `raised`, and on stderr.)
1 failed
~~~

## Finding the cause

The check names e_gb read over p_qd in seed_rows, as the forecast had it. A cure would place e_gb in a zone where it stays alone until finish_rest. Which lines of src take from, rewind or measure the zones, so that the free bytes behind e_hidt_b in wave_b can be judged?

~~~text
$ grep -rnE 'wave_|a\["|arena\[|\.high|zone\.end|self\.gb|p\.gb\b|e\.gb\b' src
src/gmlpl/plan.py:10:        t = a["front"].take
src/gmlpl/plan.py:11:        env.gmlp_weights = a["front"].at
src/gmlpl/plan.py:14:        at = a["front"].at
src/gmlpl/plan.py:16:        env.gmlp_positions = at, a["front"].at
src/gmlpl/plan.py:21:        t = a["link"].take
src/gmlpl/plan.py:28:        self.cols = Columns(env, a["link"], "g", 6, vec)
src/gmlpl/plan.py:30:            a["wave_" + w].rewind()
src/gmlpl/plan.py:31:        self.w = {w: Wave(env, a["wave_" + w], k, w, env.eva_part_end[w]) for w in c.WAVES}
src/gmlpl/plan.py:32:        self.part3 = a["wave_a"].take("g_part3", [96, c.D])
src/schedule.py:33:ZONES = (("const", 1792), ("front", 43520), ("main", 22528), ("wave_a", 33920), ("wave_b", 44288), ("side", 58496), ("link", 8192))
src/schedule.py:71:    with meet(env, "b", e.gb[:], eb.rows[0][:]) as m:
src/schedule.py:176:        k = Constants(env, env.arena["const"])
src/schedule.py:179:        env.block_diagonal = env.arena["wave_a"].end - 9216
src/common/arena.py:9:        self.nc, self.name, self.start, self.end, self.at, self.high = nc, name, start, end, start, start
src/common/arena.py:18:        self.high = max(self.high, self.at)
src/whispd/plan.py:8:        t = a["side"].take
src/whispd/plan.py:11:        env.whisp_kept = a["side"].at
src/whispd/plan.py:15:        at = a["side"].at
src/whispd/plan.py:18:        env.whisp_source = at, a["side"].at
src/whispd/plan.py:23:        at = a["side"].at
src/whispd/plan.py:26:        a["side"].rewind(at)
src/whispd/plan.py:29:        at = env.whisp_outputs = a["side"].at
src/whispd/plan.py:32:        end = a["side"].at
src/whispd/plan.py:33:        a["side"].rewind(at)
src/whispd/plan.py:36:        assert a["side"].at == end
src/whispd/plan.py:42:        self.cols = Columns(env, a["side"], "w", 7, vec)
src/whispd/plan.py:46:        zone = env.arena["main"]
src/whispd/plan.py:79:        zone = env.arena["wave_a"]
src/pythia410/plan.py:8:        zone = a["wave_a"]
src/pythia410/plan.py:15:        a["front"].rewind()
src/pythia410/plan.py:16:        self.vc = [a["front"].take(f"p_vc{i}", [128, n, c.COLS]) for i, n in enumerate(c.SPLIT)]
src/pythia410/plan.py:17:        self.wdown = [None, a["front"].take("p_wdown1", [128, c.FK, c.D // 2])]
src/pythia410/plan.py:18:        assert a["front"].at <= env.gmlp_weights
src/pythia410/plan.py:19:        a["front"].rewind(env.gmlp_positions[0])
src/pythia410/plan.py:20:        self.wdown[0] = a["front"].take("p_wdown0", [128, c.FK, c.D // 2])
src/pythia410/plan.py:21:        assert a["front"].at <= env.gmlp_positions[1]
src/pythia410/plan.py:22:        zone = a["side"]
src/pythia410/plan.py:41:        zone = a["main"]
src/eva02/plan.py:8:        t = a["front"].take
src/eva02/plan.py:18:        self.ln1 = [NormBuffers(a["front"], f"e_ln1_{i}", 128, c.D, k.power) for i in range(c.SLOTS)]
(54 lines in all)
~~~

The size formula of a tile decides whether 2048 bytes more fit in wave_b. How does Zone.take round and check its sizes?

~~~text
$ cat -n src/common/arena.py | sed -n '1,60p'
1	from concourse import mybir
2	BF16, F32, U8 = mybir.dt.bfloat16, mybir.dt.float32, mybir.dt.uint8
3	WIDTH = {BF16: 2, F32: 4, U8: 1}
4	BASE = 16512
5	TOP = 229312
6	HOME = (0, 0, 1, 1, 2, 2, 3, 4)
7	class Zone:
8	    def __init__(self, nc, name, start, end):
9	        self.nc, self.name, self.start, self.end, self.at, self.high = nc, name, start, end, start, start
10	    def take(self, name, shape, dtype=BF16):
11	        size = WIDTH[dtype]
12	        for n in shape[1:]:
13	            size *= n
14	        size = (size + 31) // 32 * 32
15	        assert self.at + size <= self.end, f"zone {self.name}: {name} needs {size} bytes, {self.end - self.at} left"
16	        tensor = self.nc.alloc_sbuf_tensor_at(name, list(shape), dtype, offset=self.at)
17	        self.at += size
18	        self.high = max(self.high, self.at)
19	        return tensor
20	    def rewind(self, to=None):
21	        self.at = self.start if to is None else to
22	class Arena:
23	    def __init__(self, nc, zones):
24	        self.nc = nc
25	        assert nc.sbuf_base <= BASE
26	        self.slab = nc.alloc_sbuf_tensor("arena", [128, TOP - nc.sbuf_base], U8)
27	        at, self.zones = BASE, {}
28	        for name, size in zones:
29	            self.zones[name] = Zone(nc, name, at, at + size)
30	            at += size
31	        assert at <= TOP, f"zones reach {at - TOP} bytes past the end"
32	        self.pairs = [nc.alloc_psum_tensor(f"banks{i}", [128, 1 + (i < 3), 512], F32) for i in range(5)]
33	    def __getitem__(self, name):
34	        return self.zones[name]
35	    def homes(self, banks):
36	        return [self.pairs[i] for i in sorted({HOME[b] for b in banks})]
37	    def bank(self, i, n=512, rows=128):
38	        return self.pairs[HOME[i]][:rows, i % 2 if i < 6 else 0, :n]
39	    def bank16(self, i, n=1024, rows=128):
40	        return self.pairs[HOME[i]][:].bitcast(BF16)[:rows, i % 2 if i < 6 else 0, :n]
41	    def pair(self, i, n=512, rows=128):
42	        return self.pairs[i][:rows, :, :n]
~~~

NormBuffers is the one tile group of the wave_b sum not yet read. How many bytes does e_ln2_b take?

~~~text
$ cat -n src/common/norm.py | sed -n '1,24p'
1	from concourse.mybir import AluOpType as Alu
2	from src.common.arena import F32
3	from src.common.section import wait
4	STATS = 6
5	def chunks(n, most=512):
6	    parts = -(-n // most)
7	    while n % parts:
8	        parts += 1
9	    return parts, n // parts
10	class NormBuffers:
11	    def __init__(self, zone, name, rows, n, power):
12	        self.power = power
13	        parts, _ = chunks(n)
14	        self.rows = rows
15	        self.st = zone.take(f"{name}_st", [rows, parts, STATS], F32)
16	        self.mv = zone.take(f"{name}_mv", [rows, 2], F32)
17	def power(env, s, x, eps, power, ready, busy=False):
18	    nc = env.nc
19	    engine, mark = (nc.gpsimd, s.pool) if busy else (nc.vector, s.dve)
20	    wait(engine, ready)
21	    wait(nc.gpsimd, mark(engine.tensor_scalar(out=x, in0=x, scalar1=eps, scalar2=None, op0=Alu.add)))
22	    return s.pool(nc.gpsimd.tensor_tensor(out=x, in0=x, in1=power, op=Alu.pow))
23	def row_stats(env, s, buf, src, eps, ready=None, busy=False):
24	    nc = env.nc
~~~

In own.py sum_ffn sums 32 rows and rest 16 rows. Which of own.scale, seed_ffn, gain_and_bias and rest of the changed file use e_gb?

~~~text
$ cat -n src/eva02/own.py | sed -n '30,100p'
30	    done = row_apply_parts(env, s, w.ln, w.xn, w.x1, [t, copied])
31	    s.keep(copied, env.arena.pairs[pair])
32	    s.keep(done, w.x1)
33	def low(env, s, w):
34	    t = s.pool(env.nc.gpsimd.tensor_tensor(out=w.xo[:], in0=w.x1[:], in1=high(w.x1), op=Alu.subtract))
35	    s.keep(t, w.x1, w.xo)
36	def scale(env, s, p, k, w, bank, slots):
37	    nc, rows = env.nc, slice(16 * slots.start, 16 * slots.stop)
38	    n = rows.stop - rows.start
39	    mean, r, shift = (w.mv[rows, i:i + 1] for i in range(3))
40	    t = power(env, s, r, c.EPS, k.power[rows], s.dve(nc.vector.bn_aggr(out=w.mv[rows, 0:2], in_=w.st_own[rows])))
41	    s.keep(t, w.st_own, k.power)
42	    wait(nc.vector, t)
43	    s.dve(nc.vector.tensor_scalar(out=w.diag[rows, 0, :n], in0=k.ident[rows, rows], scalar1=r, scalar2=None, op0=Alu.mult))
44	    wait(nc.vector, s.dve(nc.vector.tensor_scalar(out=shift, in0=mean, scalar1=r, scalar2=-1.0, op0=Alu.mult, op1=Alu.mult)))
45	    t = s.dve(nc.vector.tensor_scalar(out=w.diag[rows, 1, :n], in0=k.ident[rows, rows], scalar1=shift, scalar2=None, op0=Alu.mult))
46	    s.keep(t, w.mv)
47	    spread, lin = env.arena.bank(bank, n), env.arena.bank(bank, 64 + n, 16)[:, 64:]
48	    wait(nc.tensor, t, s.used.get(bank))
49	    nc.tensor.matmul(spread, lhsT=k.many[rows, :], rhs=w.diag[rows, 0, :n], start=True, stop=True)
50	    nc.tensor.matmul(lin, lhsT=k.even[rows, :], rhs=w.diag[rows, 1, :n], start=True, stop=False)
51	    t = s.pe(nc.tensor.matmul(lin, lhsT=k.odd[rows, :], rhs=k.ident[rows, rows], start=False, stop=True))
52	    s.keep(t, w.diag, k.many, k.even, k.odd, k.ident)
53	    wait(nc.vector, t)
54	    for i, b in enumerate(slots):
55	        s.dve(nc.vector.tensor_tensor(out=w.pick[:, b, :n], in0=pick(k, len(slots), i), in1=spread, op=Alu.mult))
56	    t = s.used[bank] = s.dve(nc.vector.tensor_copy(w.lin[:, rows], lin))
57	    s.keep(t, w.pick, w.lin, k.ident, k.picks[16][0], *env.arena.homes([bank]))
58	def gain_and_bias(env, s, p, k, banks, free):
59	    nc, a = env.nc, env.arena
60	    wait(nc.vector, free)
61	    for i, name in enumerate(("g_hid", "b_hid")):
62	        u = s.dve(nc.vector.tensor_copy(p.gbcol[:, :, i], p.cols2.block(name, c.FFK)[:c.FFW, :]))
63	    s.keep(u, p.cols2.cols)
64	    wait(nc.tensor, u, free, *[s.used.get(bank) for bank in banks])
65	    for h, bank in enumerate(banks):
66	        for j in range(c.FFK):
67	            mm = nc.tensor.matmul(a.bank(bank, 512, 2), lhsT=p.gbcol[:, j, :], rhs=p.wdown[:, j, h * 512:(h + 1) * 512], start=j == 0, stop=j == c.FFK - 1)
68	        t = s.pe(mm)
69	        wait(nc.scalar, t)
70	        u = s.used[bank] = s.act(nc.scalar.copy(p.gbrow[:, h * 512:(h + 1) * 512], a.bank(bank, 512, 2)))
71	        s.keep(u, *a.homes([bank]))
72	    s.keep(t, p.gbcol, p.wdown)
73	    s.keep(u, p.gbrow)
74	def seed_ffn(env, s, p, k, w, pair, whole):
75	    eye = k.ident[:32, :32]
76	    seeds = [(k.ones[:, :32], p.brow[1]), (w.lin[:, :32], p.gb)] + [(eye, high(w.x1)), (eye, w.xo)] * whole
77	    t = seed_rows(env, s, Halves(env.arena, pair, 32, 512), seeds)
78	    s.keep(t, p.brow[1], w.lin, p.gb, k.ones, env.arena.pairs[pair])
79	    if whole:
80	        s.keep(t, w.x1, w.xo, k.ident)
81	def sum_ffn(env, s, k, w, pair):
82	    ps = Halves(env.arena, pair, 32, 512)
83	    ticks = add_rows(env, s, k, ps, w.land, 2, 16, w.pick)
84	    s.keep(ticks[-1], w.land, w.pick)
85	    return ps, ticks
86	def add_residual(env, s, w, ps, ticks, rows=slice(0, 32)):
87	    for h in range(2):
88	        wait(env.nc.vector, ticks[h])
89	        t = s.dve(env.nc.vector.tensor_tensor(out=w.out[rows, ps.cols(h)], in0=ps[h], in1=w.x1[rows, ps.cols(h)], op=Alu.add))
90	    s.keep(t, w.out, w.x1, ps.home)
91	    return t
92	def rest(env, s, p, k, w, pair):
93	    ps = Halves(env.arena, pair, 16, 512)
94	    seed_rows(env, s, ps, [(k.ones[:, :16], p.brow[1]), (w.lin[:, 32:48], p.gb)])
95	    ticks = add_rows(env, s, k, ps, w.land[:, 2:3, :], 1, 16, w.pick[:, 2:3, :16])
96	    s.keep(ticks[-1], w.land, w.pick, w.lin, p.gb, p.brow[1], k.ones)
97	    add_residual(env, s, w, ps, ticks, slice(32, 48))
98	def copy_out(env, s, w, ps, ready, pair):
99	    for h in range(2):
100	        wait(env.nc.scalar, ready[h])
~~~

Zone.take rounds each size to 32 bytes, and norm.py lines 15-16 give e_ln2_b 64+32 bytes. own.py lines 76 and 94 of the changed source read p.gb for wave b. The gmlp tiles of wave_b rewind to its start, and their lines put g_mv_b last. Does e_gb keep its bytes until both reads once it lies behind e_hidt_b?

The message names e_gb read over bytes of p_qd in seed_rows. The change makes seed_ffn for wave b (own.py line 76) and rest (line 94) seed w.lin times p.gb; before, p.gb was last used by the wave a seeds. src/eva02/plan.py takes e_gb from wave_a, beyond offset 26112, while PythiaPlan puts p_qd at offset 24704 to 33920. whisp.feed_forward clears p_qd before eva.finish_rest reads e_gb, so the new read in rest meets foreign bytes. Zone wave_b has room: its eva02 tiles come to 24576+2304+2048+4096+2048+96+2016+96+192+32+128+192+96+2304 = 40224 of 44288 bytes, so e_gb with 2048 bytes fits, ending at 42272.

~~~diff
--- a/src/eva02/plan.py
+++ b/src/eva02/plan.py
@@ -44,7 +44,7 @@
         self.w = {w: Wave(env, a["wave_" + w], k, w) for w in c.WAVES}
         self.gbcol = t("e_gbcol", [c.FFW, c.FFK, 2])
         self.gbrow = a["wave_a"].take("e_gbrow", [2, c.D])
-        self.gb = a["wave_a"].take("e_gb", [16, c.D])
+        self.gb = a["wave_b"].take("e_gb", [16, c.D])
         self.cols = Columns(env, a["main"], "e", 6, [(n, s("eva02_" + n), 128) for n in ("b_q", "b_k", "b_v")])
 class Wave:
     def __init__(self, env, zone, k, w):
~~~

The build likely succeeds, the read of e_gb in finish_rest should find its own bytes and the conflict with p_qd should be gone. The check likely passes; the order of the fill pieces and of the new meets, not fully read, is the remaining risk.

~~~text
tile_stack_eva02_gmlpl_whispd_pythia410.py: 50 modules, 2845 lines
Relative error of output 0 in the simulator: 5.281e-03
Relative error of output 1 in the simulator: 6.379e-03
Relative error of output 2 in the simulator: 7.812e-03
Relative error of output 3 in the simulator: 8.293e-03
1 passed
~~~

## Why

The change makes `seed_ffn` for wave b and `rest` multiply `w.lin` by `p.gb`. `src/eva02/plan.py` took `e_gb` from zone `wave_a`, and `PythiaPlan` puts `p_qd` over the last 9216 bytes of that zone, which include `e_gb`. `whisp.feed_forward` runs the memset of `p_qd` before `eva.finish_rest` calls `rest`. The failed run names `e_gb` read in `seed_rows` in conflict with `p_qd`. It does not name the caller of `seed_rows`; the schedule order points to `rest`. Taking `e_gb` from `wave_b` instead, with the rest of the change kept, passed.

In these runs, reading `e_gb` after `p_qd` had been cleared over its bytes failed, while the wave a seeds reading it before that clear, as in the original source, and the later reads from `wave_b` held.

Read before the verdict: src/schedule.py:25-104, src/schedule.py:104-183, src/eva02/plan.py:1-80, src/pythia410/plan.py:1-70, src/gmlpl/plan.py:6-80, src/common/section.py:1-80, src/whispd/steps.py:74-108, src/eva02/steps.py:76-155, src/whispd/plan.py:58-110.
